# Will this change to a Trainium2 kernel pass its check?

The kernel runs 3 model parts in a row (glmedge, zamba, falcon3) on the 8 cores of one Trainium2 chip. It is written with Tile and Bass and kept as a source tree under src/, which a build step joins into one file. The check builds it, runs it in the instruction-level simulator with the race detector on, and compares the outputs with a reference. The source before the change passes.

## The change

~~~diff
--- a/src/common/sems.py
+++ b/src/common/sems.py
@@ -1,7 +1,7 @@
 from types import SimpleNamespace
 from src.common import exchange, stream
 NAMES = """
-    const_dve const_pool early angles small vec_pe vec_dve x0 x1 x2
+    const_dve const_pool early angles small steps vec_pe vec_dve x0 x1 x2
     prep_pe prep_dve tab_dve tab_pe tab_act own_act own_pool stat_act norm_act norm_pe bc_act
     qkv_pe qkv_act qkv_dve perm_pe v_act
     att_pe att_max att_act att_dve att_tp att_pt att_pv att_mix
--- a/src/common/vectors.py
+++ b/src/common/vectors.py
@@ -6,7 +6,7 @@
     ("cosn", "const", 5664, [128, 3, 32], BF16), ("sinn", "const", 5856, [128, 3, 32], BF16), ("xown", "state", 12288, [128, 3, 256], BF16),
 ]
 GM, ZA, GO, FA, COS, SIN, TAPS = 0, 2, 4, 8, 10, 11, 12
-SMALL = 16 * 17
+SMALL = 16 * 16
 def gain(k):
     k.sp.dma_start(out=k.t.gain[:], in_=k.ins["glmedge_g_a"].rearrange("(p k) -> p k", k=16)).then_inc(k.s.early, 16)
 def angles(k):
@@ -14,7 +14,7 @@
         k.sp.dma_start(out=tile[:], in_=k.ins["glmedge_" + name].rearrange("(b p) i -> p b i", p=128)).then_inc(k.s.angles, 16)
 def load(k):
     t, ins = k.t, k.ins
-    put = lambda out, source: k.sp.dma_start(out=out, in_=source).then_inc(k.s.small, 16)
+    put = lambda out, source: k.act.dma_start(out=out, in_=source).then_inc(k.s.small, 16)
     put(t.xown[:], ins["glmedge_x"].rearrange("(b p) d -> p b d", p=128)[:, :, bass.ds(k.pid * 256, 256)])
     for row, n, name in ((GM, 2, "glmedge_g_m"), (ZA, 2, "zamba_g_a"), (GO, 4, "zamba_g_o"), (FA, 2, "falcon3_g_a")):
         put(t.rows[row:row + n, :], ins[name].rearrange("(m p) -> m p", p=128))
@@ -27,7 +27,9 @@
     put(t.rows[TAPS + 16:TAPS + 20, 64:128], taps[:, bass.ds(pair * 64 + 4352, 64)])
     for i, name in enumerate(("dt_bias", "a_log", "skip")):
         put(t.heads[:, i, :], ins["zamba_" + name][:].unsqueeze(0).to_broadcast([128, 8]))
-    put(t.wdt[:], ins["zamba_w_dt"].rearrange("(k p) c -> p k c", p=128))
+def steps(k):
+    k.sp.dma_start(out=k.t.wdt[:], in_=k.ins["zamba_w_dt"].rearrange("(k p) c -> p k c", p=128)).then_inc(k.s.steps, 16)
+    return []
 def turn(k, half):
     k.pe.wait_ge(k.s.small, SMALL)
     k.pe.transpose(half, k.t.rows[:], k.t.ident[0:32, 0:32]).then_inc(k.s.vec_pe, 1)
--- a/src/glmedge/ffn.py
+++ b/src/glmedge/ffn.py
@@ -6,7 +6,7 @@
 def _x(k, c, b):
     return exchange.place(k, exchange.X1, b)[:, c // 2, c % 2 * 128:c % 2 * 128 + 128]
 def _weights(k, up, j):
-    return stream.area(k, (plan.WG, plan.WU)[up], 3, 16, 768)[:, :, j * 128:(j + 1) * 128]
+    return stream.area(k, plan.WGU[j // 3], 3, 2, 16, 384)[:, up, :, j % 3 * 128:j % 3 * 128 + 128]
 def statistics(k, b):
     k.act.preload_act_table_set(norm.TABLE)
     k.act.wait_ge(k.s.recv[exchange.X1][b], 16)
@@ -17,8 +17,8 @@
 def project_block(k, b):
     s = k.s
     if b == 0:
-        for slot in (plan.WG, plan.WG + 1, plan.WU, plan.WU + 1):
-            k.pe.wait_ge(s.full[slot], 32)
+        for up in range(2):
+            k.pe.wait_ge(s.full[plan.WGU[0] + up], 32)
         k.pe.wait_ge(s.att_act, 6)
     k.pe.wait_ge(s.recv[exchange.X1][b], 16)
     for up in range(2):
@@ -36,6 +36,8 @@
     else:
         k.pe.wait_ge(s.ffn_dve, {4: 5, 5: 11}[j])
     for up in range(2):
+        if j == 3:
+            k.pe.wait_ge(s.full[plan.WGU[1] + up], 32)
         w, ps = _weights(k, up, j), k.bank[BANKS[j][up]]
         for b in range(3):
             last = matmul.run(k, ps[:, b * 128:(b + 1) * 128], [(w[:, c, :], _x(k, c, b)) for c in range(16)])
--- a/src/glmedge/loads.py
+++ b/src/glmedge/loads.py
@@ -7,14 +7,19 @@
     kv = (plan.WKV, None, [(to[:, i], _w(k, n).rearrange("(p k) c -> p k c", k=16)) for i, n in enumerate(("w_k", "w_v"))])
     to, of = stream.view(k, plan.WQ, 16, 256), _w(k, "w_q").rearrange("(p k) c -> p k c", k=16)
     return [kv, (plan.WQ, None, [(to[:, a:a + 8, :], of[:, a:a + 8, :]) for a in (0, 8)])]
-def rest(k):
+def _columns(k, first, half):
+    to, out = stream.area(k, first, 3, 2, 16, 384), []
+    for i, name in enumerate(("w_gate", "w_up")):
+        of = _w(k, name).rearrange("(k p) c -> p k c", p=128)[:, :, 384 * half:384 * half + 384]
+        out.append((first + i, None, [(to[:, i, a:a + 8, :], of[:, a:a + 8, :]) for a in (0, 8)]))
+    return out
+def early(k):
     to, of = stream.view(k, plan.WO, 16, 256), _w(k, "w_o").rearrange("(k p) c -> p k c", p=128)
-    out = [(plan.WO, None, [(to[:, a:a + 8, :], of[:, a:a + 8, :]) for a in (0, 8)])]
-    for first, name in ((plan.WG, "w_gate"), (plan.WU, "w_up")):
-        to, of = stream.area(k, first, 3, 16, 768), _w(k, name).rearrange("(k p) c -> p k c", p=128)
-        out += [(first + i, None, [(to[:, a:a + 4, :], of[:, a:a + 4, :]) for a in (8 * i, 8 * i + 4)]) for i in range(2)]
-    of = _w(k, "w_down").rearrange("(j p) c -> p j c", p=128)
-    for i, free in enumerate(((k.s.recv[exchange.X1][1], 16), None, (k.s.qkv_pe, 3))):
+    return [(plan.WO, None, [(to[:, a:a + 8, :], of[:, a:a + 8, :]) for a in (0, 8)])] + _columns(k, plan.WGU[0], 0)
+def late(k):
+    k.sp.wait_ge(k.s.recv[exchange.X1][1], 16)
+    out, of = _columns(k, plan.WGU[1], 1), _w(k, "w_down").rearrange("(j p) c -> p j c", p=128)
+    for i, free in enumerate((None, None, (k.s.qkv_pe, 3))):
         to = stream.view(k, plan.WD[i], 2, 2048)
         out.append((plan.WD[i], free, [(to[:, j], of[:, 2 * i + j]) for j in range(2)]))
     return out
--- a/src/glmedge/plan.py
+++ b/src/glmedge/plan.py
@@ -12,6 +12,6 @@
     ("gs", "scratch", 0, [128, 2, 384], F32), ("us", "scratch", 3072, [128, 2, 384], F32), ("silu", "scratch", 6144, [128, 2, 384], F32),
     ("sq", "scratch", 11776, [128, 2, 2, 128], BF16),
 ]
-WKV, WQ, WO, WG, WU, WD = 0, 1, 2, 3, 6, (9, 10, 0)
+WKV, WQ, WO, WGU, WD = 0, 1, 2, (3, 6), (9, 10, 0)
 FULL_WD = (32, 32, 64)
 
--- a/src/schedule.py
+++ b/src/schedule.py
@@ -15,9 +15,9 @@
     for b in range(3):
         prep.fetch(k, b)
     vectors.angles(k)
-    stream.emit(k, loads.first(k))
+    for layer_loads in (loads.first, loads.early, vectors.steps, loads.late, zloads.early, zloads.last, floads.keys, floads.loads, floads.last):
+        stream.emit(k, layer_loads(k))
     vectors.load(k)
-    stream.emit(k, loads.rest(k) + zloads.early(k) + zloads.gate(k) + zloads.last(k) + floads.keys(k) + floads.loads(k) + floads.last(k))
     k.act.preload_act_table_set(norm.TABLE)
     consts.emit(k)
     prep.gain(k)
--- a/src/zamba/dt.py
+++ b/src/zamba/dt.py
@@ -4,6 +4,7 @@
     s = k.s
     if b == 0:
         k.pe.wait_ge(s.ffn_dve, 16)
+        k.pe.wait_ge(s.steps, 16)
     x = exchange.place(k, exchange.X2, b)
     pairs = [(x[:, c // 2, c % 2 * 128:c % 2 * 128 + 128], k.t.wdt[:, c, :]) for c in range(16)]
     matmul.run(k, k.bank[4][:, 8 * b:8 * b + 8], pairs).then_inc(s.dt_pe, 1)
--- a/src/zamba/loads.py
+++ b/src/zamba/loads.py
@@ -12,11 +12,10 @@
     u, pair = k.ins["zamba_w_u"].rearrange("(k p) c -> p k c", p=128), k.pid // 2
     to = stream.view(k, plan.PG, 16, 128)
     out = [(plan.PG, (s.oproj_pe, 3), [(to[:, :, 64 * i:64 * i + 64], u[:, :, bass.ds(pair * 64 + c, 64)]) for i, c in enumerate((4096, 4352))])]
-    out += _halves(k, plan.V, u[:, :, bass.ds(k.pid * 512, 512)], ((s.qkv_pe, 3), (s.ffn_pe, 11)))
-    return out
-def gate(k):
-    return _halves(k, plan.Z, k.ins["zamba_w_z"].rearrange("(k p) c -> p k c", p=128), ((k.s.recv[exchange.X2][2], 16), None))
+    out += _halves(k, plan.V, u[:, :, bass.ds(k.pid * 512, 512)], ((s.qkv_pe, 3), (s.ffn_pe, 5)))
+    return out + _halves(k, plan.Z, k.ins["zamba_w_z"].rearrange("(k p) c -> p k c", p=128), (None, None))
 def last(k):
+    k.sp.wait_ge(k.s.recv[exchange.X2][2], 16)
     of, out = k.ins["zamba_w_o"].rearrange("(j p) c -> p j c", p=128), []
     for i, slot in enumerate(plan.O):
         to = stream.view(k, slot, 2, 2048)
~~~

## Review

The change moves vector loads to another queue, regroups the gate and up weights, and alters several waits. What stands in src/schedule.py from line 80 on, and in which order are the later stages issued?

~~~text
$ cat -n src/schedule.py | sed -n '80,159p'
80	        ffn.activate_block(k, b)
81	    for j in range(2, 6):
82	        ffn.project(k, j)
83	        ffn.activate(k, j)
84	    zprep.emit(k)
85	    down.project(k, 0, FRONT + REAR)
86	    down.project(k, 1, FRONT + REAR)
87	    down.add(k, 0)
88	    down.project(k, 2, FRONT)
89	    down.hand_over(k, 0)
90	    down.project(k, 2, REAR)
91	    down.add(k, 1)
92	def zamba_front(k):
93	    project.statistics(k, 0)
94	    project.project(k, 0, 0)
95	    down.hand_over(k, 1)
96	    project.project(k, 0, 1)
97	    dt.project(k, 0)
98	    down.add(k, 2)
99	    down.tell(k)
100	    project.spread(k, 0)
101	    project.scale(k, 0)
102	    project.statistics(k, 1)
103	    project.project(k, 1, 0)
104	    down.hand_over(k, 2)
105	    for b in range(2):
106	        down.store(k, b)
107	    project.project(k, 1, 1)
108	    dt.project(k, 1)
109	    project.spread(k, 1)
110	    project.scale(k, 1)
111	    zprep.factors(k)
112	    project.statistics(k, 2)
113	    project.project(k, 2, 0)
114	    project.project(k, 2, 1)
115	    dt.project(k, 2)
116	    dt.softplus(k)
117	    project.spread(k, 2)
118	    project.scale(k, 2)
119	    down.store(k, 2)
120	    dt.run(k)
121	    for i in range(4):
122	        conv.convolve(k, i)
123	    dt.turn(k)
124	    for i in range(4, 6):
125	        conv.convolve(k, i)
126	    link.products(k)
127	    for part in range(2):
128	        project.gate(k, 0, part)
129	    for r in range(3):
130	        link.values(k, r)
131	def zamba_back(k):
132	    turn = lambda *which: [keys.turn(k, i) for i in which]
133	    for g in range(2):
134	        scan.fade(k, 0, g, 0)
135	        turn(g)
136	    project.gate_silu(k, 0)
137	    project.gate(k, 1, 0)
138	    scan.mix(k, 0, 0)
139	    scan.mix(k, 0, 1)
140	    gate.emit(k, 0)
141	    scan.fade(k, 1, 0, 0)
142	    turn(2)
143	    scan.fade(k, 1, 0, 1)
144	    turn(3, 4)
145	    zoproj.project(k, 0, FRONT)
146	    gate.sums(k, 0)
147	    zoproj.project(k, 0, REAR)
148	    for b in range(3):
149	        outputs.arrived(k, 0, b)
150	    scan.fade(k, 1, 1, 0)
151	    turn(5, 6)
152	    scan.fade(k, 1, 1, 1)
153	    turn(7, 8)
154	    project.gate(k, 1, 1)
155	    project.gate_silu(k, 1)
156	    scan.mix(k, 1, 0)
157	    scan.mix(k, 1, 1)
158	    gate.emit(k, 1)
159	    for part in range(2):
~~~

How does src/common/stream.py place slots and signal them, and how does emit treat a wait that guards an entry?

~~~text
$ cat -n src/common/stream.py | sed -n '1,60p'
1	from src.common import exchange
2	from src.common.types import BF16
3	SLOTS, SLOT_BYTES, LATE = 12, 8192, 11
4	PLAN = [
5	    ("weights", "weights", 0, [128, LATE, SLOT_BYTES // 2], BF16),
6	    ("late", "gather", exchange.SPARE, [128, SLOT_BYTES // 2], BF16),
7	]
8	def view(k, slot, *dims):
9	    flat = k.t.weights[:, slot, :] if slot < LATE else k.t.late[:]
10	    n = 1
11	    for d in dims:
12	        n *= d
13	    names = " ".join(f"d{j}" for j in range(len(dims)))
14	    return flat[:, 0:n].rearrange(f"p ({names}) -> p {names}", **{f"d{j}": d for j, d in enumerate(dims)})
15	def area(k, slot, count, *dims):
16	    flat = k.t.weights[:, slot:slot + count, :].rearrange("p s c -> p (s c)")
17	    names = " ".join(f"d{j}" for j in range(len(dims)))
18	    return flat.rearrange(f"p ({names}) -> p {names}", **{f"d{j}": d for j, d in enumerate(dims)})
19	def emit(k, loads):
20	    for slot, free, parts in loads:
21	        if free is not None:
22	            k.sp.wait_ge(*free)
23	        assert len(parts) == 2
24	        for out, source in parts:
25	            k.sp.dma_start(out=out, in_=source).then_inc(k.s.full[slot], 16)
~~~

Lines 8 to 25 of src/common/stream.py show a view of one slot (slots 0 to 10 on the weights tile, slot 11 on the late tile) and an area of several slots of the weights tile, with two increments of 16 per entry on full[slot] from the SP queue. Hazards named: reused slot bytes with shifted reads, full counts, lost waits, SP order, and the small and steps semaphores. Which lines use full?

~~~text
$ grep -rnE '\bfull\b|FULL' src
src/common/stream.py:25:            k.sp.dma_start(out=out, in_=source).then_inc(k.s.full[slot], 16)
src/common/sems.py:22:    s.full = ring("full", stream.SLOTS)
src/build.py:3:The modules import each other as usual, by full path: "from src.common.arena import place", "from src.common import arena".
src/build.py:53:                sys.exit(f"{path_of(name)}:{n.lineno}: import src modules at the top of the file, by full path")
src/zamba/project.py:12:            k.pe.wait_ge(s.full[plan.PG], plan.FULL_PG)
src/zamba/project.py:14:                k.pe.wait_ge(s.full[plan.V[i]], plan.FULL_V[i])
src/zamba/project.py:45:                k.pe.wait_ge(s.full[plan.Z[i]], plan.FULL_Z[i])
src/zamba/plan.py:18:FULL_PG, FULL_V, FULL_Z, FULL_O = 64, (64, 64), (64, 32), (64, 64)
src/zamba/oproj.py:8:            k.pe.wait_ge(s.full[plan.O[i]], plan.FULL_O[i])
src/glmedge/down.py:8:            k.pe.wait_ge(s.full[plan.WD[i]], plan.FULL_WD[i])
src/glmedge/plan.py:16:FULL_WD = (32, 32, 64)
src/glmedge/ffn.py:21:            k.pe.wait_ge(s.full[slot], 32)
src/glmedge/qkv.py:10:            k.pe.wait_ge(s.full[plan.WKV], 32)
src/glmedge/qkv.py:11:            k.pe.wait_ge(s.full[plan.WQ], 32)
src/glmedge/oproj.py:11:        k.pe.wait_ge(s.full[plan.WO], 32)
src/falcon3/plan.py:15:FULL_K, FULL_V, FULL_Q, FULL_WK, FULL_WV, FULL_O = (32, 64), (96, 96), (64, 96), 32, 96, (64, 96)
src/falcon3/attend.py:44:        k.pe.wait_ge(s.full[plan.V[i]], plan.FULL_V[i])
src/falcon3/qkv.py:24:        k.pe.wait_ge(s.full[plan.Q[i]], plan.FULL_Q[i])
src/falcon3/qkv.py:25:    k.pe.wait_ge(s.full[plan.WK], plan.FULL_WK)
src/falcon3/qkv.py:26:    k.pe.wait_ge(s.full[plan.WV], plan.FULL_WV)
src/falcon3/oproj.py:8:        k.pe.wait_ge(s.full[plan.O[i]], plan.FULL_O[i])
src/falcon3/keys.py:10:        k.pe.wait_ge(s.full[plan.K[i]], plan.FULL_K[i])
~~~

Line 3 of src/common/stream.py sets the slot size; the slot numbers of the consumers are still to be seen. Which waits and which slots do the zamba loads in src/zamba/loads.py use?

~~~text
$ cat -n src/zamba/loads.py | sed -n '1,40p'
1	import concourse.bass as bass
2	from src.common import exchange, stream
3	from src.zamba import plan
4	def _halves(k, slots, of, free):
5	    out = []
6	    for i, slot in enumerate(slots):
7	        to = stream.view(k, slot, 8, 512)
8	        out.append((slot, free[i], [(to[:, a:a + 4, :], of[:, 8 * i + a:8 * i + a + 4, :]) for a in (0, 4)]))
9	    return out
10	def early(k):
11	    s = k.s
12	    u, pair = k.ins["zamba_w_u"].rearrange("(k p) c -> p k c", p=128), k.pid // 2
13	    to = stream.view(k, plan.PG, 16, 128)
14	    out = [(plan.PG, (s.oproj_pe, 3), [(to[:, :, 64 * i:64 * i + 64], u[:, :, bass.ds(pair * 64 + c, 64)]) for i, c in enumerate((4096, 4352))])]
15	    out += _halves(k, plan.V, u[:, :, bass.ds(k.pid * 512, 512)], ((s.qkv_pe, 3), (s.ffn_pe, 11)))
16	    return out
17	def gate(k):
18	    return _halves(k, plan.Z, k.ins["zamba_w_z"].rearrange("(k p) c -> p k c", p=128), ((k.s.recv[exchange.X2][2], 16), None))
19	def last(k):
20	    of, out = k.ins["zamba_w_o"].rearrange("(j p) c -> p j c", p=128), []
21	    for i, slot in enumerate(plan.O):
22	        to = stream.view(k, slot, 2, 2048)
23	        out.append((slot, None, [(to[:, j], of[:, 2 * i + j]) for j in range(2)]))
24	    return out
~~~

The slot numbers behind the zamba names used in the changed loads are not shown yet. Which lines of src/ assign the slots in the plans, or read weights through stream.view or stream.area?

~~~text
$ grep -rnE 'stream\.(view|area)|^W[A-Z]+.* = |^[A-Z, ]+ = .*[0-9]|plan\.(WG|WU|WD|Z|V|PG|O)\b' src
src/schedule.py:12:FRONT, REAR = (0, 1), (2, 3)
src/common/outputs.py:2:PLAN = [("nat", "state", 12288, [128, 3, 256], BF16)]
src/common/arena.py:7:FIRST, END = 16512, 229344
src/common/arena.py:9:STATE = CONST + 7168
src/common/arena.py:10:MESSAGE = STATE + 14080
src/common/arena.py:11:GATHER = MESSAGE + 17536
src/common/arena.py:12:WEIGHTS = GATHER + exchange.BYTES
src/common/arena.py:14:SCRATCH = KEYS + 18720
src/common/consts.py:8:IDENT, PERM, TRI, MASKS, PICK, QM = 10, 12, 3, 5, 9, 10
src/common/util.py:7:GROUPS = [list(range(8))]
src/common/vectors.py:8:GM, ZA, GO, FA, COS, SIN, TAPS = 0, 2, 4, 8, 10, 11, 12
src/common/vectors.py:9:SMALL = 16 * 17
src/common/exchange.py:3:KIND = ("mix", "x1", "part", "x2", "zpart")
src/common/exchange.py:5:WIDTH = (256, 258, 258, 258, 258)
src/common/exchange.py:6:BYTES = 3 * 3 * 8 * 258 * 2
src/common/exchange.py:7:SPARE = 12384
src/common/exchange.py:8:CREDITS = 2
src/common/types.py:4:GROUPS = [list(range(8))]
src/common/types.py:5:T = 384
src/zamba/project.py:5:    return stream.view(k, slots[c // 8], 8, 512)[:, c % 8, cols]
src/zamba/project.py:12:            k.pe.wait_ge(s.full[plan.PG], plan.FULL_PG)
src/zamba/project.py:14:                k.pe.wait_ge(s.full[plan.V[i]], plan.FULL_V[i])
src/zamba/project.py:21:        matmul.run(k, k.bank[b % 2][:, j * 128:(j + 1) * 128], [(_weights(k, plan.V, c, slice(j * 128, j * 128 + 128)), _x(k, c, b)) for c in range(16)])
src/zamba/project.py:23:        w = stream.view(k, plan.PG, 16, 128)
src/zamba/project.py:45:                k.pe.wait_ge(s.full[plan.Z[i]], plan.FULL_Z[i])
src/zamba/project.py:50:        last = matmul.run(k, k.bank[0][:, j * 128:(j + 1) * 128], [(_weights(k, plan.Z, c, slice(j * 128, j * 128 + 128)), _x(k, c, b)) for c in range(16)])
src/zamba/plan.py:17:PG, V, Z, O = 2, (1, 3), (4, 5), (6, 7)
src/zamba/loads.py:7:        to = stream.view(k, slot, 8, 512)
src/zamba/loads.py:13:    to = stream.view(k, plan.PG, 16, 128)
src/zamba/loads.py:14:    out = [(plan.PG, (s.oproj_pe, 3), [(to[:, :, 64 * i:64 * i + 64], u[:, :, bass.ds(pair * 64 + c, 64)]) for i, c in enumerate((4096, 4352))])]
src/zamba/loads.py:15:    out += _halves(k, plan.V, u[:, :, bass.ds(k.pid * 512, 512)], ((s.qkv_pe, 3), (s.ffn_pe, 11)))
src/zamba/loads.py:18:    return _halves(k, plan.Z, k.ins["zamba_w_z"].rearrange("(k p) c -> p k c", p=128), ((k.s.recv[exchange.X2][2], 16), None))
src/zamba/loads.py:21:    for i, slot in enumerate(plan.O):
src/zamba/loads.py:22:        to = stream.view(k, slot, 2, 2048)
src/zamba/oproj.py:8:            k.pe.wait_ge(s.full[plan.O[i]], plan.FULL_O[i])
src/zamba/oproj.py:11:    weights = lambda j: stream.view(k, plan.O[j // 2], 2, 2048)[:, j % 2, :]
src/glmedge/down.py:8:            k.pe.wait_ge(s.full[plan.WD[i]], plan.FULL_WD[i])
src/glmedge/down.py:10:    weights = lambda j: stream.view(k, plan.WD[j // 2], 2, 2048)[:, j % 2, :]
src/glmedge/plan.py:2:SCALE = 0.088388348
src/glmedge/plan.py:15:WKV, WQ, WO, WG, WU, WD = 0, 1, 2, 3, 6, (9, 10, 0)
(69 lines in all)
~~~

The diff shows only fragments of the feed-forward stage. Which steps of src/glmedge/ffn.py increment ffn_pe, and which columns does each step read?

~~~text
$ cat -n src/glmedge/ffn.py | sed -n '1,80p'
1	from src.common import exchange, matmul, norm, stream
2	from src.common.types import AF, OP
3	from src.glmedge import plan
4	BLOCK_BANKS = (4, 6, 7)
5	BANKS = {2: (0, 1), 3: (2, 3), 4: (4, 6), 5: (0, 1)}
6	def _x(k, c, b):
7	    return exchange.place(k, exchange.X1, b)[:, c // 2, c % 2 * 128:c % 2 * 128 + 128]
8	def _weights(k, up, j):
9	    return stream.area(k, (plan.WG, plan.WU)[up], 3, 16, 768)[:, :, j * 128:(j + 1) * 128]
10	def statistics(k, b):
11	    k.act.preload_act_table_set(norm.TABLE)
12	    k.act.wait_ge(k.s.recv[exchange.X1][b], 16)
13	    norm.gathered(k, 3 + b, exchange.sums(k, exchange.X1, b), 2048, k.t.eps6)
14	def spread(k, b):
15	    k.pe.wait_ge(k.s.own_act, 2)
16	    norm.spread(k, 3 + b, 5, 3 * b + 9)
17	def project_block(k, b):
18	    s = k.s
19	    if b == 0:
20	        for slot in (plan.WG, plan.WG + 1, plan.WU, plan.WU + 1):
21	            k.pe.wait_ge(s.full[slot], 32)
22	        k.pe.wait_ge(s.att_act, 6)
23	    k.pe.wait_ge(s.recv[exchange.X1][b], 16)
24	    for up in range(2):
25	        for j in range(2):
26	            w = _weights(k, up, j)
27	            pairs = [(w[:, c, :], _x(k, c, b)) for c in range(16)]
28	            last = matmul.run(k, k.bank[BLOCK_BANKS[b]][:, (2 * up + j) * 128:(2 * up + j + 1) * 128], pairs)
29	    last.then_inc(s.ffn_pe, 1)
30	def project(k, j):
31	    s = k.s
32	    if j == 2:
33	        k.pe.wait_ge(s.att_mix, 3)
34	    elif j == 3:
35	        k.pe.wait_ge(s.ss_dve, 3)
36	    else:
37	        k.pe.wait_ge(s.ffn_dve, {4: 5, 5: 11}[j])
38	    for up in range(2):
39	        w, ps = _weights(k, up, j), k.bank[BANKS[j][up]]
40	        for b in range(3):
41	            last = matmul.run(k, ps[:, b * 128:(b + 1) * 128], [(w[:, c, :], _x(k, c, b)) for c in range(16)])
42	        last.then_inc(s.ffn_pe, 1)
43	def _finish(k, step, silu, gs, us, out):
44	    k.act.wait_ge(k.s.ffn_dve, 3 * step + 1)
45	    k.act.activation(silu, gs, AF.Silu).then_inc(k.s.ffn_act, 1)
46	    k.dve.wait_ge(k.s.ffn_act, step + 1)
47	    k.dve.wait_ge(k.s.ffn_dve, 3 * step + 2)
48	    k.dve.tensor_tensor(out=out, in0=silu, in1=us, op=OP.mult).then_inc(k.s.ffn_dve, 1)
49	def activate_block(k, b):
50	    t, s, i, ps = k.t, k.s, b % 2, k.bank[BLOCK_BANKS[b]]
51	    pair = lambda a: a.rearrange("p (j t) -> p j t", j=2)
52	    bc = t.bc[:, 3 + b, :].unsqueeze(1).to_broadcast([128, 2, 128])
53	    k.dve.wait_ge(s.bc_act, 4 + b)
54	    k.dve.wait_ge(s.ffn_pe, b + 1)
55	    for up, to in ((0, t.gs), (1, t.us)):
56	        k.dve.tensor_tensor(out=pair(to[:, i, 0:256]), in0=pair(ps[:, up * 256:up * 256 + 256]), in1=bc, op=OP.mult).then_inc(s.ffn_dve, 1)
57	    _finish(k, b, pair(t.silu[:, i, 0:256]), pair(t.gs[:, i, 0:256]), pair(t.us[:, i, 0:256]), t.hid[:, 0:2, b * 128:(b + 1) * 128])
58	def activate(k, j):
59	    t, s, i, step = k.t, k.s, (j + 1) % 2, j + 1
60	    rows = t.bc[:, 3:6, :].rearrange("p b t -> p (b t)")
61	    for up, to in ((0, t.gs), (1, t.us)):
62	        k.dve.wait_ge(s.ffn_pe, 2 * j + up)
63	        k.dve.tensor_tensor(out=to[:, i], in0=k.bank[BANKS[j][up]][:, 0:384], in1=rows, op=OP.mult).then_inc(s.ffn_dve, 1)
64	    _finish(k, step, t.silu[:, i], t.gs[:, i], t.us[:, i], t.hid[:, j, :])
~~~

The diff moves the puts of vectors.load from the SP queue to the Activation queue. Which tiles does src/common/vectors.py load, with how many increments of small, and what does it wait for?

~~~text
$ cat -n src/common/vectors.py | sed -n '1,65p'
1	import concourse.bass as bass
2	from src.common.types import BF16, F32
3	PLAN = [
4	    ("rows", "const", 4864, [32, 128], BF16), ("vec", "const", 5120, [128, 32], F32), ("heads", "const", 5248, [128, 3, 8], BF16),
5	    ("gain", "const", 5312, [128, 16], BF16), ("gainf", "const", 5344, [128, 16], F32), ("wdt", "const", 5408, [128, 16, 8], BF16),
6	    ("cosn", "const", 5664, [128, 3, 32], BF16), ("sinn", "const", 5856, [128, 3, 32], BF16), ("xown", "state", 12288, [128, 3, 256], BF16),
7	]
8	GM, ZA, GO, FA, COS, SIN, TAPS = 0, 2, 4, 8, 10, 11, 12
9	SMALL = 16 * 17
10	def gain(k):
11	    k.sp.dma_start(out=k.t.gain[:], in_=k.ins["glmedge_g_a"].rearrange("(p k) -> p k", k=16)).then_inc(k.s.early, 16)
12	def angles(k):
13	    for tile, name in ((k.t.cosn, "cos"), (k.t.sinn, "sin")):
14	        k.sp.dma_start(out=tile[:], in_=k.ins["glmedge_" + name].rearrange("(b p) i -> p b i", p=128)).then_inc(k.s.angles, 16)
15	def load(k):
16	    t, ins = k.t, k.ins
17	    put = lambda out, source: k.sp.dma_start(out=out, in_=source).then_inc(k.s.small, 16)
18	    put(t.xown[:], ins["glmedge_x"].rearrange("(b p) d -> p b d", p=128)[:, :, bass.ds(k.pid * 256, 256)])
19	    for row, n, name in ((GM, 2, "glmedge_g_m"), (ZA, 2, "zamba_g_a"), (GO, 4, "zamba_g_o"), (FA, 2, "falcon3_g_a")):
20	        put(t.rows[row:row + n, :], ins[name].rearrange("(m p) -> m p", p=128))
21	    put(t.rows[COS:COS + 1, :], ins["falcon3_cos"][:, :])
22	    put(t.rows[SIN:SIN + 1, :], ins["falcon3_sin"][:, :])
23	    taps, pair = ins["zamba_taps"], k.pid // 2
24	    for b in range(4):
25	        put(t.rows[TAPS + 4 * b:TAPS + 4 * b + 4, :], taps[:, bass.ds(k.pid * 512 + b * 128, 128)])
26	    put(t.rows[TAPS + 16:TAPS + 20, 0:64], taps[:, bass.ds(pair * 64 + 4096, 64)])
27	    put(t.rows[TAPS + 16:TAPS + 20, 64:128], taps[:, bass.ds(pair * 64 + 4352, 64)])
28	    for i, name in enumerate(("dt_bias", "a_log", "skip")):
29	        put(t.heads[:, i, :], ins["zamba_" + name][:].unsqueeze(0).to_broadcast([128, 8]))
30	    put(t.wdt[:], ins["zamba_w_dt"].rearrange("(k p) c -> p k c", p=128))
31	def turn(k, half):
32	    k.pe.wait_ge(k.s.small, SMALL)
33	    k.pe.transpose(half, k.t.rows[:], k.t.ident[0:32, 0:32]).then_inc(k.s.vec_pe, 1)
~~~

src/glmedge/ffn.py lines 29 and 42 give ffn_pe 3 after three blocks and 5 after column group 2; SMALL drops from 17 to 16 puts by one. Slots 6 and 7 are reused by zamba O. Which slots does src/falcon3/plan.py name, and which tiles does it place?

~~~text
$ grep -rnE . src/falcon3/plan.py
1:from src.common.types import BF16, F32
2:SCALE = 0.0625
3:S5, S4 = 5 * 8192, 4 * 8192
4:PLAN = [
5:    ("kT", "keys", 0, [128, 16, 2, 258], BF16), ("qm", "keys", 16512, [128, 2, 544], BF16), ("yo", "keys", 0, [32, 2048], BF16),
6:    ("m_x3", "message", 16000, [128, 8, 96], BF16), ("xr", "message", 14464, [128, 8, 96], BF16),
7:    ("fin", "weights", S4, [128, 8, 256], F32),
8:    ("sx", "weights", S5, [128, 2, 32], BF16), ("fsq", "weights", S5 + 128, [128, 2, 32], BF16), ("fss", "weights", S5 + 256, [128, 16], F32),
9:    ("frs", "weights", S5 + 320, [128, 16], F32), ("fa", "weights", S5 + 384, [128, 8, 16], F32), ("ft", "weights", S5 + 896, [128, 2, 3, 16], F32),
10:    ("fp", "weights", S5 + 1280, [32, 258], BF16), ("fpT", "weights", S5 + 1824, [128, 2, 32], BF16), ("fpb", "weights", S5 + 1952, [128, 32], F32),
11:    ("fnew", "weights", S5 + 2080, [128, 2, 16, 2], F32), ("fmT", "weights", S5 + 2336, [128, 2, 16, 2], BF16), ("fstat", "weights", S5 + 2464, [32, 4], F32),
12:    ("part", "weights", S5 + 2496, [128, 256], F32), ("fsum", "keys", 4096, [128, 2, 512], F32), ("fy", "keys", 8192, [128, 16, 2, 16], BF16),
13:]
14:K, V, Q, WK, WV, O = (8, 9), (3, 2), (10, 0), 11, 1, (8, 9)
15:FULL_K, FULL_V, FULL_Q, FULL_WK, FULL_WV, FULL_O = (32, 64), (96, 96), (64, 96), 32, 96, (64, 96)
~~~

The change weakens the old wait for ffn_pe 11 on the SP queue, which later entries may have relied on. Which entries of src/falcon3/loads.py carry their own wait, and into which slots?

~~~text
$ cat -n src/falcon3/loads.py | sed -n '1,60p'
1	from src.common import stream
2	from src.falcon3 import plan
3	def _cache(k, slots, name, free):
4	    out = []
5	    for i, slot in enumerate(slots):
6	        of = k.ins["falcon3_" + name][8 * i:8 * i + 8].rearrange("b o (s two) e -> s (b o) (two e)", two=2)
7	        to = stream.view(k, slot, 8, 512)
8	        out.append((slot, free[i], [(to[:, a:a + 4, :], of[:, a:a + 4, :]) for a in (0, 4)]))
9	    return out
10	def keys(k):
11	    return _cache(k, plan.K, "k_past", (None, (k.s.down_pe, 12)))
12	def loads(k):
13	    s, w = k.s, lambda name: k.ins["falcon3_" + name].rearrange("(k p) c -> p k c", p=128)
14	    out, used = [], (s.zp_pe, 3)
15	    for i, slot in enumerate(plan.Q):
16	        to = stream.view(k, slot, 8, 512)
17	        out.append((slot, None, [(to[:, a:a + 4, :], w("w_q")[:, 8 * i + a:8 * i + a + 4, :]) for a in (0, 4)]))
18	    for slot, name, free in ((plan.WK, "w_k", None), (plan.WV, "w_v", used)):
19	        to = stream.view(k, slot, 16, 256)
20	        out.append((slot, free, [(to[:, a:a + 8, :], w(name)[:, a:a + 8, :]) for a in (0, 8)]))
21	    return out + _cache(k, plan.V, "v_past", (None, None))
22	def last(k):
23	    out, w = [], k.ins["falcon3_w_o"].rearrange("(k p) c -> p k c", p=128)
24	    for i, slot in enumerate(plan.O):
25	        to = stream.view(k, slot, 2, 2048)
26	        out.append((slot, ((k.s.kt_pe, 16), (k.s.x3_here, 16))[i], [(to[:, a], w[:, 2 * i + a, :]) for a in (0, 1)]))
27	    return out
~~~

Slot 8 for keys, src/falcon3/loads.py line 11, and the late slot have no wait of their own. The wait for X2 block 2 carries slot 8; the late slot also comes after the wait for down_pe 12 of the second keys entry. The removed wdt put lowers the small total, and every reader of the tiles needs a wait. Which lines of src/ use small, early, angles or turn, and which read xown, heads, wdt or rows?

~~~text
$ grep -rnE 's\.(small|early|angles)\b|SMALL|vectors\.turn|t\.(xown|heads|wdt|rows)\b|vec_pe|vec_dve' src
src/schedule.py:17:    vectors.angles(k)
src/schedule.py:20:    stream.emit(k, loads.rest(k) + zloads.early(k) + zloads.gate(k) + zloads.last(k) + floads.keys(k) + floads.loads(k) + floads.last(k))
src/common/vectors.py:9:SMALL = 16 * 17
src/common/vectors.py:11:    k.sp.dma_start(out=k.t.gain[:], in_=k.ins["glmedge_g_a"].rearrange("(p k) -> p k", k=16)).then_inc(k.s.early, 16)
src/common/vectors.py:14:        k.sp.dma_start(out=tile[:], in_=k.ins["glmedge_" + name].rearrange("(b p) i -> p b i", p=128)).then_inc(k.s.angles, 16)
src/common/vectors.py:17:    put = lambda out, source: k.sp.dma_start(out=out, in_=source).then_inc(k.s.small, 16)
src/common/vectors.py:18:    put(t.xown[:], ins["glmedge_x"].rearrange("(b p) d -> p b d", p=128)[:, :, bass.ds(k.pid * 256, 256)])
src/common/vectors.py:20:        put(t.rows[row:row + n, :], ins[name].rearrange("(m p) -> m p", p=128))
src/common/vectors.py:21:    put(t.rows[COS:COS + 1, :], ins["falcon3_cos"][:, :])
src/common/vectors.py:22:    put(t.rows[SIN:SIN + 1, :], ins["falcon3_sin"][:, :])
src/common/vectors.py:25:        put(t.rows[TAPS + 4 * b:TAPS + 4 * b + 4, :], taps[:, bass.ds(k.pid * 512 + b * 128, 128)])
src/common/vectors.py:26:    put(t.rows[TAPS + 16:TAPS + 20, 0:64], taps[:, bass.ds(pair * 64 + 4096, 64)])
src/common/vectors.py:27:    put(t.rows[TAPS + 16:TAPS + 20, 64:128], taps[:, bass.ds(pair * 64 + 4352, 64)])
src/common/vectors.py:29:        put(t.heads[:, i, :], ins["zamba_" + name][:].unsqueeze(0).to_broadcast([128, 8]))
src/common/vectors.py:30:    put(t.wdt[:], ins["zamba_w_dt"].rearrange("(k p) c -> p k c", p=128))
src/common/vectors.py:32:    k.pe.wait_ge(k.s.small, SMALL)
src/common/vectors.py:33:    k.pe.transpose(half, k.t.rows[:], k.t.ident[0:32, 0:32]).then_inc(k.s.vec_pe, 1)
src/common/sems.py:4:    const_dve const_pool early angles small vec_pe vec_dve x0 x1 x2
src/zamba/dt.py:8:    pairs = [(x[:, c // 2, c % 2 * 128:c % 2 * 128 + 128], k.t.wdt[:, c, :]) for c in range(16)]
src/zamba/dt.py:15:        k.dve.scalar_tensor_tensor(out=t.dx[:, b, :], in0=k.bank[4][:, 8 * b:8 * b + 8], scalar=t.rs[:, 6 + b:7 + b], in1=t.heads[:, 0, :], op0=OP.mult, op1=OP.add).then_inc(s.dt_dve, 1)
src/zamba/prep.py:20:    heads = t.heads[:, 2, :].rearrange("p (b two) -> p b two", two=2)
src/zamba/prep.py:26:    k.act.activation(t.ea[:], t.heads[:, 1, :], AF.Exp).then_inc(s.zc_act, 1)
src/glmedge/prep.py:9:    k.dve.wait_ge(s.early, 16)
src/glmedge/prep.py:13:    k.dve.wait_ge(s.angles, 32)
src/glmedge/prep.py:61:    k.pe.wait_ge(s.small, vectors.SMALL)
src/glmedge/prep.py:64:            k.pe.transpose(half[:, m * 384 + b * 128:m * 384 + (b + 1) * 128], t.xown[:, b, m * 128:(m + 1) * 128], t.ident[:])
src/glmedge/prep.py:65:    vectors.turn(k, half[:, 768:800])
src/glmedge/prep.py:66:    k.act.wait_ge(s.vec_pe, 1)
~~~

src/zamba/prep.py line 26 reads heads on Activation after the wait at src/glmedge/prep.py line 66. Slots 6, 7 and 8 now rest on the X2 receive; does that count include the core's own message? The readers of X2 places and of V, PG and Z are still open. Which waits does src/zamba/project.py issue before it reads each of them?

~~~text
$ cat -n src/zamba/project.py | sed -n '1,66p'
1	from src.common import exchange, matmul, norm, stream
2	from src.common.types import AF, OP
3	from src.zamba import plan
4	def _weights(k, slots, c, cols):
5	    return stream.view(k, slots[c // 8], 8, 512)[:, c % 8, cols]
6	def _x(k, c, b):
7	    return exchange.place(k, exchange.X2, b)[:, c // 2, c % 2 * 128:c % 2 * 128 + 128]
8	def project(k, b, part):
9	    s = k.s
10	    if part == 0:
11	        if b == 0:
12	            k.pe.wait_ge(s.full[plan.PG], plan.FULL_PG)
13	            for i in range(2):
14	                k.pe.wait_ge(s.full[plan.V[i]], plan.FULL_V[i])
15	            k.pe.wait_ge(s.down_act, 6)
16	            k.pe.wait_ge(s.down_dve, 6)
17	        elif b == 2:
18	            k.pe.wait_ge(s.zu_dve, 2)
19	        k.pe.wait_ge(s.recv[exchange.X2][b], 16)
20	    for j in (2 * part, 2 * part + 1):
21	        matmul.run(k, k.bank[b % 2][:, j * 128:(j + 1) * 128], [(_weights(k, plan.V, c, slice(j * 128, j * 128 + 128)), _x(k, c, b)) for c in range(16)])
22	    if part:
23	        w = stream.view(k, plan.PG, 16, 128)
24	        matmul.run(k, k.bank[2 + b % 2][:, 0:128], [(w[:, c, :], _x(k, c, b)) for c in range(16)]).then_inc(s.zp_pe, 1)
25	def statistics(k, b):
26	    k.act.preload_act_table_set(norm.TABLE)
27	    k.act.wait_ge(k.s.recv[exchange.X2][b], 16)
28	    norm.gathered(k, 6 + b, exchange.sums(k, exchange.X2, b), 2048, k.t.eps5)
29	def spread(k, b):
30	    if b > 0:
31	        k.pe.wait_ge(k.s.out_act, 2)
32	    norm.spread(k, 6 + b, 5, 18 + 3 * b)
33	def scale(k, b):
34	    t, s, cols = k.t, k.s, slice(4 + b * 128, 132 + b * 128)
35	    k.dve.wait_ge(s.zc_dve, 21)
36	    k.dve.wait_ge(s.bc_act, 7 + b)
37	    k.dve.wait_ge(s.zp_pe, b + 1)
38	    k.dve.tensor_tensor(out=t.u[:, 0:4, cols], in0=k.bank[b % 2][:].rearrange("p (j t) -> p j t", j=4), in1=t.bc[:, b, :].unsqueeze(1).to_broadcast([128, 4, 128]), op=OP.mult).then_inc(s.zu_dve, 1)
39	    k.dve.tensor_tensor(out=t.u[:, 4, cols], in0=k.bank[2 + b % 2][:, 0:128], in1=t.bc[:, b, :], op=OP.mult).then_inc(s.zu_dve, 1)
40	def gate(k, b, part):
41	    s = k.s
42	    if part == 0:
43	        if b == 0:
44	            for i in range(2):
45	                k.pe.wait_ge(s.full[plan.Z[i]], plan.FULL_Z[i])
46	            k.pe.wait_ge(s.cv_dve, 3)
47	        else:
48	            k.pe.wait_ge(s.z_dve, 2 * b - 1)
49	    for j in (2 * part, 2 * part + 1):
50	        last = matmul.run(k, k.bank[0][:, j * 128:(j + 1) * 128], [(_weights(k, plan.Z, c, slice(j * 128, j * 128 + 128)), _x(k, c, b)) for c in range(16)])
51	    if part:
52	        last.then_inc(s.z_pe, 1)
53	def gate_silu(k, b):
54	    t, s = k.t, k.s
55	    k.dve.wait_ge(s.z_pe, b + 1)
56	    k.dve.wait_ge(s.z_dve, 2 * b)
57	    k.dve.wait_ge(s.cv_pe, 6)
58	    k.dve.tensor_tensor(out=t.zs[:].rearrange("p (j t) -> p j t", j=4), in0=k.bank[0][:].rearrange("p (j t) -> p j t", j=4),
59	                        in1=t.bc[:, b, :].unsqueeze(1).to_broadcast([128, 4, 128]), op=OP.mult).then_inc(s.z_dve, 1)
60	    k.act.wait_ge(s.z_dve, 2 * b + 1)
61	    k.act.wait_ge(s.cv_dve, 6)
62	    k.act.activation(t.th[:], t.zs[:], AF.Tanh, scale=0.5).then_inc(s.z_act, 1)
63	    k.dve.wait_ge(s.z_act, b + 1)
64	    if b == 2:
65	        k.dve.wait_ge(s.gt_dve, 3)
66	    k.dve.scalar_tensor_tensor(out=t.sz[:, b % 2, :], in0=t.th[:], scalar=1.0, in1=t.zs[:], op0=OP.add, op1=OP.mult).then_inc(s.z_dve, 1)
~~~

The path from the last feed-forward read to the receipt of X2 block 2 goes through the down stage. Which waits and increments does src/glmedge/down.py hold?

~~~text
$ cat -n src/glmedge/down.py | sed -n '1,60p'
1	from src.common import exchange, norm, outputs, partial, stream, vectors
2	from src.common.types import AF, OP
3	from src.glmedge import plan
4	def project(k, b, span):
5	    t, s = k.t, k.s
6	    if (b, span[0]) == (0, 0):
7	        for i in range(3):
8	            k.pe.wait_ge(s.full[plan.WD[i]], plan.FULL_WD[i])
9	        k.pe.wait_ge(s.ffn_dve, 21)
10	    weights = lambda j: stream.view(k, plan.WD[j // 2], 2, 2048)[:, j % 2, :]
11	    features = [t.hid[:, j, b * 128:(b + 1) * 128] for j in range(6)]
12	    partial.groups(k, b, b, span, (0, 1, 2, 3), weights, features, (s.down_pe, s.down_act, s.down_dve))
13	    if span[-1] == 3:
14	        k.pool.wait_ge(s.down_act, 2 * b + 2)
15	        k.pool.wait_ge(s.down_dve, 2 * b + 2)
16	        exchange.send(k, exchange.PART, b, t.m_part[:, b % 2, :, 0:256], s.part_sent[b % 2])
17	def add(k, b):
18	    t, s, cols, ps = k.t, k.s, slice(b * 128, (b + 1) * 128), k.bank[6 + b % 2]
19	    k.pe.wait_ge(s.recv[exchange.PART][b], 16)
20	    k.pe.wait_ge(s.ffn_dve, 17)
21	    if b == 2:
22	        k.pe.wait_ge(s.ss_dve, 4)
23	    partial.add(k, exchange.PART, b, ps[:, 0:256]).then_inc(s.add_pe, 1)
24	    k.dve.wait_ge(s.add_pe, b + 1)
25	    k.dve.tensor_tensor(out=t.x2[:, :, cols], in0=ps[:, 0:256].rearrange("p (m t) -> p m t", m=2), in1=t.x1[:, :, cols], op=OP.add).then_inc(s.x2_dve, 1)
26	    k.dve.wait_ge(s.x2_dve, 3 * b + 1)
27	    for m in range(2):
28	        k.dve.tensor_scalar(out=t.m_x2[:, b, m * 128:(m + 1) * 128], in0=t.x2[:, m, cols], scalar1=t.vec[:, vectors.ZA + m:vectors.ZA + m + 1], scalar2=None, op0=OP.mult).then_inc(s.x2_dve, 1)
29	    k.act.wait_ge(s.x2_dve, 3 * b + 1)
30	    k.act.wait_ge(s.ss_pe, (2, 3, 4)[b])
31	    k.act.activation(t.sq[:, b % 2], t.x2[:, :, cols], AF.Square).then_inc(s.x2_act, 1)
32	def hand_over(k, b):
33	    s, ps = k.s, k.bank[6 + b % 2]
34	    k.pe.wait_ge(s.x2_act, b + 1)
35	    norm.partial(k, k.t.sq[:, b % 2], ps[:, 256:257])
36	    norm.attach(k, 4 + b, ps[:, 256:257], k.t.m_x2[:, b, 256:])
37	    if b == 0:
38	        k.pool.wait_ge(s.credit[0], 16)
39	    k.pool.wait_ge(s.ss_dve, 4 + b)
40	    k.pool.wait_ge(s.x2_dve, 3 * b + 3)
41	    exchange.send(k, exchange.X2, b, k.t.m_x2[:, b, :], s.sent)
42	def store(k, b):
43	    k.pe.wait_ge(k.s.bc_act, (7, 7, 9)[b])
44	    k.pe.wait_ge(k.s.out_act, b)
45	    k.pe.wait_ge(k.s.x2_dve, 3 * b + 1)
46	    outputs.turn(k, 0, b, k.t.x2, k.bank[5][:])
47	    outputs.send(k, 0, b)
48	def tell(k):
49	    k.pool.wait_ge(k.s.add_pe, 3)
50	    exchange.tell(k, 1, exchange.PART)
~~~

src/glmedge/down.py lines 19-41 put the send of X2 block 2 after add_pe 3. The program id on Activation stays open. Does the changed kernel pass?

## Verdict

1. The change packs gate and up by column half (slots 3-5, then 6-8), delays the second half, moves small vector loads to Activation, and moves the X2 wait from Z to O.
2. Bytes: 2*16*384 elements equal three slots of 4096. Groups 0-2 read slots 3-5; groups 3-5 read slots 6-8.
3. V slot 3: formerly behind ffn_pe 11; Z slots 4, 5: formerly behind ffn_pe 11 and recv X2 block 2. Now both behind ffn_pe 5. ffn.py lines 29 and 42 give 3 + 2 = 5 after group 2, the last read of slots 3-5.
4. Slots 6, 7 (O) and 8 (K) weigh most: formerly behind ffn_pe 11 and recv X2 block 2, now behind ffn_pe 5 and recv X2 block 2. down.py lines 19-41 put its send after add_pe 3, behind all FFN work on PE. Project reads all eight places after the same value 16, so the core's own message likely counts.
5. Counts: full 3, 4, 6, 7 reach 32 then 64; 5 and 8 reach 32 first, as FULL_Z and FULL_K want.
6. small: 16 puts, SMALL 16*16; heads readers follow vec_pe; wdt has steps.
7. Blocking: X1 needs WO and earlier loads, emitted before that wait; Z, V, WD precede the X2 wait.
8. Open: the program id on Activation and the semaphore limit; likely harmless.

Forecast: passes.

## The check

~~~text
tile_stack_glmedge_zamba_falcon3.py: 40 modules, 1539 lines
Relative error of output 0 in the simulator: 4.443e-03
Relative error of output 1 in the simulator: 6.683e-03
Relative error of output 2 in the simulator: 7.691e-03
1 passed
~~~

## What the pass rests on

The run passed with relative errors of at most 7.691e-03, which closes the open points on the program id and the semaphore limit. Slots 6, 7 and 8 have the X2 block 2 wait in src/zamba/loads.py as their guard. Does the check fail when that wait alone is taken away?

The wait for recv X2 block 2 in last of src/zamba/loads.py keeps SP from loading zamba O into slots 6 and 7, and the keys into slot 8, while PE still reads the second half of gate and up there for groups 3 to 5. Without it the last wait ahead on SP is ffn_pe 5, reached at the end of group 2, so the O loads run against the reads of groups 3 to 5 and raise full 6 and 7 unordered with the PE waits for 32. The race detector should report the write to slot 6.

~~~diff
--- a/src/zamba/loads.py
+++ b/src/zamba/loads.py
@@ -15,7 +15,6 @@
     out += _halves(k, plan.V, u[:, :, bass.ds(k.pid * 512, 512)], ((s.qkv_pe, 3), (s.ffn_pe, 5)))
     return out + _halves(k, plan.Z, k.ins["zamba_w_z"].rearrange("(k p) c -> p k c", p=128), (None, None))
 def last(k):
-    k.sp.wait_ge(k.s.recv[exchange.X2][2], 16)
     of, out = k.ins["zamba_w_o"].rearrange("(j p) c -> p j c", p=128), []
     for i, slot in enumerate(plan.O):
         to = stream.view(k, slot, 2, 2048)
~~~

The build should succeed and the simulator should stop with a data race (RaceCondition) on the weights tile, between an SP load of zamba O into slot 6 or 7 and PE matmul reads of gate or up.

~~~text
tile_stack_glmedge_zamba_falcon3.py: 40 modules, 1538 lines
E   concourse.bass_interp.WorkerRaceCondition: Worker process crashed during simulation: 1 (exit code 1), 2 (exit code 1), 3 (exit code 1), 4 (exit code 1), 5 (exit code 1), 6 (exit code 1), 7 (exit code 1), 8 (exit code 1)
E   Worker 1 raised bass_rust.RaceCondition: Single-core race (core 0)
E   WRITE(timed_kernel/weights_133) without proper synchronization with prior op READ(timed_kernel/weights_133) which is PE instruction #785, but this WRITE is only synchronized with PE instructions through #752. The current op is SDMA packets on HWDGE queue of SP (qSPDynamicHW) engines 0,1,2,3,4,5,6,7,8,9,10,11,12,13,14,15 (#37 on engine 0).
E   Prior Instruction I-1489 :  PE Matmult out=[dt.float32@psum_set+1280:[[4096, 128], [1, 128]]] in=[dt.bfloat16@timed_kernel/g_x1_127_set+4128:[[6192, 128], [1, 128]], dt.bfloat16@timed_kernel/weights_133_set+24576:[[45056, 128], [1, 128]]] start_tensor_calc=True stop_tensor_calc=False tile_size=(128, 128) tile_position=(0, 0)  layer=timed_kernel
E   Current Instruction I-255 :  SP DMACopy out=[dt.bfloat16@timed_kernel/weights_133_set+24576:[[45056, 128], [1, 2048]]] in=[dt.bfloat16@zamba_w_o_set:[[2048, 128], [1, 2048]]] queue=qSPDynamicHW mode=Copy oob_is_err=True cce_op=AluOpType.bypass single_packet=False ant_dge_precooked=True  update:S[full6]+=16 layer=timed_kernel
E   Prior READ AP: PhysicalAccessPattern(ap=[[45056, 128], [1, 128]], offset=24576, dtype=dt.bfloat16, dynamic_ap_info=None, memref='timed_kernel/weights_133', memsetref='timed_kernel/weights_133_set', shape_register=None, bass_ap=None)
E   Current WRITE AP: PhysicalAccessPattern(ap=[[45056, 128], [1, 2048]], offset=24576, dtype=dt.bfloat16, dynamic_ap_info=None, memref='timed_kernel/weights_133', memsetref='timed_kernel/weights_133_set', shape_register=None, bass_ap=None)
E   Shadow view of prior READ:788
E   Shadow view of current WRITE:940
E   Prior Instruction Traceback:
E     File "test_sim_stack_glmedge_zamba_falcon3.py", line 1161, in test_tile_stack_glmedge_zamba_falcon3
E       _rtest()
E     File "test_sim_stack_glmedge_zamba_falcon3.py", line 867, in test_tile_stack_glmedge_zamba_falcon3
E       _ret = tile_stack_glmedge_zamba_falcon3_kernel(tc, ins, outs)
E     File "src/main.py:16, in tile_stack_glmedge_zamba_falcon3_kernel
E       schedule__run(tc, ins, outs)
E     File "src/schedule.py:202, in schedule__run
E       schedule__glmedge(k)
E     File "src/schedule.py:82, in schedule__glmedge
E       glmedge_ffn__project(k, j)
E     File "src/glmedge/ffn.py:43, in glmedge_ffn__project
E       last = common_matmul__run(k, ps[:, b * 128:(b + 1) * 128], [(w[:, c, :], glmedge_ffn___x(k, c, b)) for c in range(16)])
E     File "src/common/matmul.py:4, in common_matmul__run
E       ins = k.pe.matmul(out, lhsT, rhs, start=first and i == 0, stop=last and i == len(pairs) - 1)
E   Current Instruction Traceback:
E     File "test_sim_stack_glmedge_zamba_falcon3.py", line 1161, in test_tile_stack_glmedge_zamba_falcon3
E       _rtest()
E     File "test_sim_stack_glmedge_zamba_falcon3.py", line 867, in test_tile_stack_glmedge_zamba_falcon3
E       _ret = tile_stack_glmedge_zamba_falcon3_kernel(tc, ins, outs)
E     File "src/main.py:16, in tile_stack_glmedge_zamba_falcon3_kernel
E       schedule__run(tc, ins, outs)
E     File "src/schedule.py:201, in schedule__run
E       schedule__start(k)
E     File "src/schedule.py:19, in schedule__start
E       common_stream__emit(k, layer_loads(k))
E     File "src/common/stream.py:25, in common_stream__emit
E       k.sp.dma_start(out=out, in_=source).then_inc(k.s.full[slot], 16)
E   caused by RuntimeError: in instruction I-255: OpDebugInfo(OpDebugInfoData { op_name: None, tensorizer_id: None, filename: Some("tile_stack_glmedge_zamba_falcon3.py"), lineno: Some(168), bass_funcname: Some("common_stream__emit"), kernel_name: Some("test_tile_stack_glmedge_zamba_falcon3:timed_kernel"), 
E   (The other workers' errors are in this exception's `raised`, and on stderr.)
1 failed
~~~

## Why

In the changed kernel, gate and up columns for groups 3 to 5 lie in slots 6 to 8 of the weights tile. The zamba O loads into slots 6 and 7 stand on the SP queue behind recv X2 block 2, whose send follows add_pe 3, after the feed-forward matmuls on PE. Without that wait, the run stopped with RaceCondition: the SP write of zamba_w_o at element 24576, the start of slot 6, was not ordered after a PE read from src/glmedge/ffn.py. The runs do not isolate the ffn_pe 5 wait, the steps semaphore or slot 8. In both passing versions, the O load into slot 6 stood behind a wait reached after the feed-forward reads of that slot; with ffn_pe 5 as the last wait ahead, it raced.

Read before the verdict: src/schedule.py:80-159, src/common/stream.py:1-60, src/zamba/loads.py:1-40, src/glmedge/ffn.py:1-80, src/common/vectors.py:1-65, src/falcon3/loads.py:1-60, src/zamba/project.py:1-66, src/glmedge/down.py:1-60.
